# Will this change to a Trainium2 kernel pass its check?

The kernel runs 3 model parts in a row (pe, gru, lumina) on the 8 cores of one Trainium2 chip. It is written with Tile and Bass and kept as a source tree under src/, which a build step joins into one file. The check builds it, runs it in the instruction-level simulator with the race detector on, and compares the outputs with a reference. The source before the change passes.

## The change

~~~diff
--- a/src/gru/section.py
+++ b/src/gru/section.py
@@ -6,7 +6,7 @@
 from src.lumina import load as l_load
 from src.pe import mlp
 FREES = (5, 11, 17, 19)
-FOLDS = ((), (0, 1, 2), (3, 4, 5), (6, 7), (8, 9), (10, 11))
+FOLDS = ((), (0, 1, 2), (3, 4, 5), (6,), (7,), (8,), (9, 10, 11))
 def section(tc, a, t, k, ins, stream, tk, every):
     nc = tc.nc
     s = Sems(tc, "g", own="ho fin", pe="pb pt pr pz pn pe pl dn fm ht bt yr", act="r z n hl da kp y0", dve="y1 dv h t1 t2 zh om on hm yp yl fy y st fi fo hr rs lf lw",
@@ -82,20 +82,19 @@
         s.yl.wait(nc.vector, 1)
         ln.stats(nc, t, s, t["gyl"][:, :])
         out.add_early(nc, a, t, s)
-        down_e(nc, a, t, s, e, 5)
+        down_e(nc, a, t, s, e, 6)
         ln.mix(nc, a, t, k, s, 2)
         ln.unmix(nc, a, t, s, 2)
         ln.rstd(nc, t, k, s)
         ln.normalize_first(nc, t, s)
-        down_e(nc, a, t, s, e, 5)
+        down_e(nc, a, t, s, e, 7)
         ln.transpose(nc, a, t, k, s, t["lh1"], 2, 3)
         ln.store(nc, a, t, s, t["hn_own"][:, :, :], 2, 3)
         down_e(nc, a, t, s, e, mlp.M)
         s.z.wait(nc.tensor, c.STEPS)
         s.dn.up(mlp.spread_e(nc, a, t, stream, tk))
         s.bt.up(fold.biases(nc, a, t, stream, tk))
-        s.yp.wait(nc.tensor, 2)
-        warm(nc, a, t, 6)
+        fold.projections(nc, t, s, stream, tk, FOLDS[-1])
         s.dn.wait(nc.vector, len(FREES) + 1)
         mlp.finish_e(nc, a, t, s)
         s.bt.wait(nc.vector, 1)
--- a/src/lumina/ln.py
+++ b/src/lumina/ln.py
@@ -1,6 +1,7 @@
 from concourse import mybir
 from src.common import norm
 from src.lumina import config as c
+AF = mybir.ActivationFunctionType
 ALU = mybir.AluOpType
 def stats(nc, t, s, x):
     v = nc.vector
@@ -20,6 +21,11 @@
 def rstd(nc, t, k, s):
     s.fo.wait(nc.gpsimd, s.fo.count())
     s.rp.up(norm.rstd(nc, t["lmv"][:, 1:2], t["lmv"][:, 2:3], k.mhalf[:, 0:1], c.EPS, s.rv, -1.0))
+def rstd_on_act(nc, t, k, s):
+    mv = t["lmv"]
+    s.fo.wait(nc.scalar, s.fo.count())
+    s.rl.wait(nc.scalar, s.rl.up(nc.scalar.activation(mv[:, 2:3], mv[:, 1:2], AF.Ln, scale=-1.0, bias=k.eps6[:, 0:1])))
+    s.rp.up(nc.scalar.activation(mv[:, 2:3], mv[:, 2:3], AF.Exp, scale=-0.5))
 def normalize_first(nc, t, s):
     s.rp.wait(nc.vector, s.rp.count())
     s.hr.up(norm.normalize(nc, t["lh1"][:, :], t["gyl"][:, :], t["lmv"][:, 0:1], t["lmv"][:, 2:3]))
--- a/src/lumina/sections.py
+++ b/src/lumina/sections.py
@@ -9,10 +9,10 @@
     with tc.tile_critical(name="lumina_attention", done=done):
         for j in range(3):
             qkv.project(nc, a, t, s, j)
-        for u in range(2):
-            qkv.values(nc, a, t, s, u)
         qkv.means_and_turns(nc, a, t, k, s, (0, 1))
+        qkv.values(nc, a, t, s, 0)
         qkv.means_and_turns(nc, a, t, k, s, (2,))
+        qkv.values(nc, a, t, s, 1)
         for h in range(3):
             attention.scores(nc, a, t, s, h)
         for h in range(3):
@@ -34,15 +34,15 @@
         qkv.spread(nc, t, s)
         for j in range(3):
             qkv.scale_square(nc, t, s, j)
+        qkv.turn(nc, a, t, s, (0, 1))
+        qkv.turn(nc, a, t, s, (2,))
         for u in range(2):
             qkv.store_values(nc, a, t, s, u)
-        qkv.turn(nc, a, t, s, (0, 1))
-        qkv.turn(nc, a, t, s, (2,))
         attention.divide(nc, a, t, s)
         close(nc, a, s, done, "dve act pe", [(s.sd, ["lsend"])])
 def project(tc, a, t, k, ins, stream, tk):
     nc = tc.nc
-    s = Sems(tc, "lo", own="ho fin", pe="pj fm ht", dve="rb m4 xt xm st fi fo hs hr", pool="rv rp")
+    s = Sems(tc, "lo", own="ho fin", pe="pj fm ht", act="rl rp", dve="rb m4 xt xm st fi fo hs hr")
     done = {}
     a.used.clear()
     with tc.tile_critical(name="lumina_projection", done=done):
@@ -54,12 +54,12 @@
         ln.stats(nc, t, s, t["lxm"][:, :])
         ln.mix(nc, a, t, k, s, 2)
         ln.unmix(nc, a, t, s, 2)
-        ln.rstd(nc, t, k, s)
+        ln.rstd_on_act(nc, t, k, s)
         ln.normalize_second(nc, t, s)
         ln.transpose(nc, a, t, k, s, t["lh2"], 4, 3)
         ln.store(nc, a, t, s, t["lh2_own"][:, :, :], 4, 3)
         warm(nc, a, t, 20)
-        close(nc, a, s, done, "dve pe pool", [(s.ho, ["lh2_own"])])
+        close(nc, a, s, done, "dve pe act", [(s.ho, ["lh2_own"])])
 def first_tile(tc, a, t, k, stream, tk):
     nc = tc.nc
     s = Sems(tc, "lm", own="sent hd fin", pe="pg pd", act="sg")
--- a/src/pe/back.py
+++ b/src/pe/back.py
@@ -39,7 +39,8 @@
         ln_m.stats(nc, a, t, s, "g", 1)
         ln_m.aggregate(nc, t, s, "g")
         ln_m.store(nc, a, t, s, nc.vector, "e")
-        ln_m.normalize(nc, t, s, "g")
+        for n in range(2):
+            ln_m.normalize(nc, t, s, "g", n)
         ln_m.store(nc, a, t, s, nc.vector, "g")
         for own in "eg":
             ln_m.rstd(nc, t, k, s, own)
--- a/src/pe/front.py
+++ b/src/pe/front.py
@@ -7,7 +7,7 @@
 def names(op, *numbers):
     return " ".join(f"{op}{n}" for n in numbers)
 LAST = attention.PER * len(attention.BLOCKS)
-PE = """H6 A H8 T0 H8 T1 H5 c0 H3 T2 B K0 c1 T3 Q0 c2 T4 x0 V0 c3 T5 c4 T6 K1 c5 T7 T8 y0 K2 T9 x1 V1 k0 q0
+PE = """H6 A H8 T0 H8 T1 H5 c0 H3 T2 B K0 c1 T3 Q0 c2 T4 x0 V0 c3 T5 c4 T6 K1 c5 T7 T8 y0 x1 K2 T9 V1 k0 q0
         K3 x2 V2a x3 V2b k1 k2 s0 Q1a V3a s1 s2 w0 Q1b k3 s3 w1 V3b y1 q1 s4 w2 V4 w3 s5 w4 s6 w5 Q2a s7 s8 w6 Q2b
         s9 w7 y2 s10 w8 q2 s11 w9
         """ + " ".join(f"s{n + 2} w{n}" for n in range(10, LAST - 2)) + f" w{LAST - 2} w{LAST - 1}"
--- a/src/pe/ln_m.py
+++ b/src/pe/ln_m.py
@@ -43,18 +43,19 @@
     else:
         s.fo.wait(nc.gpsimd, 2)
     s.rs.up(norm.rstd(nc, mv(t, own)[:, 1:2], rs(t, own), k.mhalf[0 : OWN[own], 0:1], c.EPS, s.ve, 1.0 if own == "g" else -1.0))
-def normalize(nc, t, s, own):
+def normalize(nc, t, s, own, n=0):
     s.rs.wait(nc.vector, ORDER[own])
     s.xc.wait(nc.vector, 1 if own == "e" else 3)
-    s.hr.up(norm.normalize(nc, t["h2_" + own][:, :], t["xb_" + own][:, :], mv(t, own)[:, 0:1], rs(t, own)))
+    cols = slice(512 * n, 512 * n + 512)
+    s.hr.up(norm.normalize(nc, t["h2_" + own][:, cols], t["xb_" + own][:, cols], mv(t, own)[:, 0:1], rs(t, own)))
 def transpose(nc, a, t, k, s, own):
     h = t["h2_" + own]
     s.hr.wait(nc.tensor, ORDER[own])
     if own == "g":
         for ch in range(c.K):
-            ps = a.bank_bf(4 + ch // 5, 96, at=128 * (ch % 5))
-            last = nc.tensor.transpose(ps, h[:, 128 * ch : 128 * ch + 128], k.ident[0:96, 0:96])
-            if ch in (4, 7):
+            s.hr.wait(nc.tensor, 2 + ch // 4)
+            last = nc.tensor.transpose(a.bank_bf(4 + ch // 4, 96, at=128 * (ch % 4)), h[:, 128 * ch : 128 * ch + 128], k.ident[0:96, 0:96])
+            if ch % 4 == 3:
                 s.tr.up(last)
     else:
         s.fo.wait(nc.tensor, 1)
@@ -71,10 +72,10 @@
 def store(nc, a, t, s, eng, own):
     on_act = eng is nc.scalar
     s.vec.wait(eng, 1)
-    s.tr.wait(eng, 2 * ORDER[own] if on_act else 2 * ORDER[own] - 1)
+    s.tr.wait(eng, {("e", True): 2, ("e", False): 1, ("g", True): 3, ("g", False): 4}[own, on_act])
     if own == "g":
-        for ch in range(5, 8) if on_act else range(5):
-            scale(nc, t, s, eng, ch, t["h2T"][:, ch, 0:96], a.bank_bf(4 + ch // 5, 96, at=128 * (ch % 5)))
+        for ch in range(4) if on_act else range(4, 8):
+            scale(nc, t, s, eng, ch, t["h2T"][:, ch, 0:96], a.bank_bf(4 + ch // 4, 96, at=128 * (ch % 4)))
     else:
         for j in range(2, 4) if on_act else range(2):
             for f in range(2):
~~~

## Review

The change touches src/gru/section.py, src/lumina/ln.py, src/lumina/sections.py, src/pe/back.py, src/pe/front.py and src/pe/ln_m.py. Which files does src/ hold, so that the memory, semaphores and helpers behind these edits can be located?

~~~text
$ wc -l src/*
     1 src/NAME
   206 src/build.py
    50 src/common/arena.py
    15 src/common/attend.py
    51 src/common/consts.py
    22 src/common/exchange.py
    18 src/common/first.py
    17 src/common/norm.py
     4 src/common/order.py
    13 src/common/rope.py
    45 src/common/sems.py
    25 src/common/stream.py
    15 src/common/turns.py
     4 src/common/warm.py
     4 src/gru/config.py
    51 src/gru/drive.py
    29 src/gru/load.py
    48 src/gru/out.py
    27 src/gru/plan.py
    79 src/gru/recur.py
   108 src/gru/section.py
    40 src/lumina/attention.py
    34 src/lumina/attention_true_max.py
    26 src/lumina/bound.py
     6 src/lumina/config.py
    36 src/lumina/fold.py
    41 src/lumina/ln.py
    41 src/lumina/load.py
    51 src/lumina/mlp.py
    41 src/lumina/mod.py
    10 src/lumina/out.py
    75 src/lumina/plan.py
    28 src/lumina/proj.py
    68 src/lumina/qkv.py
   107 src/lumina/sections.py
    20 src/lumina/tables.py
     8 src/main.py
    94 src/pe/attention.py
    50 src/pe/attention_true_max.py
    50 src/pe/back.py
     9 src/pe/config.py
   119 src/pe/front.py
    70 src/pe/ln_a.py
    94 src/pe/ln_m.py
    41 src/pe/load.py
    67 src/pe/mlp.py
    45 src/pe/mlp_section.py
    11 src/pe/out.py
    66 src/pe/plan.py
    40 src/pe/proj.py
   122 src/pe/qkv.py
    72 src/schedule.py
  2414 total
~~~

The listing shows 2414 lines, with src/pe/ln_m.py at 94 lines. In src/pe/ln_m.py, which semaphores do stats, aggregate, normalize, transpose and store raise and wait on, and in what counts, before the change?

~~~text
$ cat -n src/pe/ln_m.py | sed -n '1,80p'
1	from concourse import mybir
2	from src.common import norm
3	from src.pe import config as c
4	from src.pe.proj import OWN, READY, place
5	AF = mybir.ActivationFunctionType
6	ALU = mybir.AluOpType
7	SLOT = {"g": 10, "e": 11}
8	ORDER = {"e": 1, "g": 2}
9	def vectors(nc, a, t, k, s, stream, tk):
10	    for ticket in tk["vec"]:
11	        stream.need(nc.tensor, ticket)
12	    s.vt.up(nc.tensor.transpose(a.bank_bf(3, 64, at=64), t["vrow"][:, :], k.ident[0:64, 0:64]))
13	def store_vectors(nc, a, t, s):
14	    s.vt.wait(nc.scalar, 1)
15	    s.vec.up(nc.scalar.copy(t["vec"][:, :], a.bank_bf(3, 64, at=64)))
16	def mv(t, own):
17	    return t["mv"][0 : OWN[own], SLOT[own], :]
18	def rs(t, own):
19	    return t["rs"][0 : OWN[own], SLOT[own] : SLOT[own] + 1]
20	def stats(nc, a, t, s, own, n=0):
21	    s.pj.wait(nc.vector, READY[own, n])
22	    raw = t["raw"][0 : OWN[own], SLOT[own] - 10, 6 * n : 6 * n + 6]
23	    s.st.up(nc.vector.bn_stats(out=raw, in_=place(a, own, n)))
24	def aggregate(nc, t, s, own):
25	    parts = 2 if own == "g" else 1
26	    s.st.wait(nc.vector, READY[own, parts - 1])
27	    s.ag.up(nc.vector.bn_aggr(out=mv(t, own), in_=t["raw"][0 : OWN[own], SLOT[own] - 10, 0 : 6 * parts]))
28	    if own == "e":
29	        s.ag.wait(nc.vector, 1)
30	        s.fi.up(norm.fold_in(nc, mv(t, "e")))
31	def fold_mix(nc, a, t, k, s):
32	    s.fi.wait(nc.tensor, 1)
33	    s.vec.wait(nc.tensor, 1)
34	    s.fm.up(norm.fold_mix(nc, a.bank(3, 2), k.mix2, mv(t, "e")))
35	def fold_out(nc, a, t, s):
36	    s.fm.wait(nc.vector, 1)
37	    s.fo.up(nc.vector.tensor_copy(mv(t, "e"), a.bank(3, 2)))
38	    s.fo.wait(nc.vector, 1)
39	    s.fo.up(norm.fold_out(nc, mv(t, "e")))
40	def rstd(nc, t, k, s, own):
41	    if own == "g":
42	        s.ag.wait(nc.gpsimd, 2)
43	    else:
44	        s.fo.wait(nc.gpsimd, 2)
45	    s.rs.up(norm.rstd(nc, mv(t, own)[:, 1:2], rs(t, own), k.mhalf[0 : OWN[own], 0:1], c.EPS, s.ve, 1.0 if own == "g" else -1.0))
46	def normalize(nc, t, s, own):
47	    s.rs.wait(nc.vector, ORDER[own])
48	    s.xc.wait(nc.vector, 1 if own == "e" else 3)
49	    s.hr.up(norm.normalize(nc, t["h2_" + own][:, :], t["xb_" + own][:, :], mv(t, own)[:, 0:1], rs(t, own)))
50	def transpose(nc, a, t, k, s, own):
51	    h = t["h2_" + own]
52	    s.hr.wait(nc.tensor, ORDER[own])
53	    if own == "g":
54	        for ch in range(c.K):
55	            ps = a.bank_bf(4 + ch // 5, 96, at=128 * (ch % 5))
56	            last = nc.tensor.transpose(ps, h[:, 128 * ch : 128 * ch + 128], k.ident[0:96, 0:96])
57	            if ch in (4, 7):
58	                s.tr.up(last)
59	    else:
60	        s.fo.wait(nc.tensor, 1)
61	        for j in range(4):
62	            last = nc.tensor.transpose(a.bank_bf(3 - j // 2, 128, at=128 * (j % 2)), h[:, 128 * j : 128 * j + 128], k.ident)
63	            if j % 2:
64	                s.tr.up(last)
65	def scale(nc, t, s, eng, ch, out, ps):
66	    g, b = t["vec"][:, ch : ch + 1], t["vec"][:, 8 + ch : 9 + ch]
67	    if eng is nc.scalar:
68	        s.h2.up(eng.activation(out, ps, AF.Identity, bias=b, scale=g))
69	    else:
70	        s.h2.up(eng.tensor_scalar(out, ps, g, b, ALU.mult, ALU.add))
71	def store(nc, a, t, s, eng, own):
72	    on_act = eng is nc.scalar
73	    s.vec.wait(eng, 1)
74	    s.tr.wait(eng, 2 * ORDER[own] if on_act else 2 * ORDER[own] - 1)
75	    if own == "g":
76	        for ch in range(5, 8) if on_act else range(5):
77	            scale(nc, t, s, eng, ch, t["h2T"][:, ch, 0:96], a.bank_bf(4 + ch // 5, 96, at=128 * (ch % 5)))
78	    else:
79	        for j in range(2, 4) if on_act else range(2):
80	            for f in range(2):
~~~

The listing shows src/pe/back.py at 50 lines, calling the layer norm edited by the change. In which order does the section in src/pe/back.py issue the calls on each engine, and which semaphores does it own?

~~~text
$ cat -n src/pe/back.py | sed -n '1,50p'
1	from src.common.sems import Sems, close
2	from src.common.warm import warm
3	from src.lumina import load as l_load
4	from src.lumina import mod
5	from src.pe import ln_m, load, proj
6	def section(tc, a, t, k, ins, stream, tk):
7	    nc = tc.nc
8	    s = Sems(tc, "pb", own="h2 mv fin", pe="vt mb pj fm tr xr sd", act="vec xc", dve="pp wo st ag fi fo hr", pool="ve rs")
9	    done = {}
10	    a.used.clear()
11	    with tc.tile_critical(name="pe_back", done=done):
12	        mod.product(nc, a, t, s, stream, tk, range(12))
13	        mod.bias(nc, a, t, s, stream, tk)
14	        ln_m.vectors(nc, a, t, k, s, stream, tk)
15	        proj.seed(nc, a, t, k, s)
16	        proj.project(nc, a, t, s, "e")
17	        proj.project(nc, a, t, s, "g", 0)
18	        ln_m.fold_mix(nc, a, t, k, s)
19	        proj.project(nc, a, t, s, "g", 1)
20	        ln_m.turn_residual(nc, a, t, k, s, 0)
21	        ln_m.transpose(nc, a, t, k, s, "e")
22	        ln_m.turn_residual(nc, a, t, k, s, 1)
23	        ln_m.transpose(nc, a, t, k, s, "g")
24	        warm(nc, a, t, 4, 0)
25	        ln_m.store_vectors(nc, a, t, s)
26	        mod.store(nc, a, t, s)
27	        proj.keep(nc, a, t, s, "e")
28	        for n in range(2):
29	            proj.keep(nc, a, t, s, "g", n)
30	        for own in "eg":
31	            ln_m.store(nc, a, t, s, nc.scalar, own)
32	        proj.prepare(nc, t, s, stream, tk)
33	        proj.fold_scale(nc, t, s, stream, tk)
34	        ln_m.stats(nc, a, t, s, "e")
35	        ln_m.aggregate(nc, t, s, "e")
36	        ln_m.stats(nc, a, t, s, "g", 0)
37	        ln_m.fold_out(nc, a, t, s)
38	        ln_m.normalize(nc, t, s, "e")
39	        ln_m.stats(nc, a, t, s, "g", 1)
40	        ln_m.aggregate(nc, t, s, "g")
41	        ln_m.store(nc, a, t, s, nc.vector, "e")
42	        ln_m.normalize(nc, t, s, "g")
43	        ln_m.store(nc, a, t, s, nc.vector, "g")
44	        for own in "eg":
45	            ln_m.rstd(nc, t, k, s, own)
46	        s.sd.wait(nc.sync, 1)
47	        tk["w_down"] = load.down(nc, t, ins, stream, range(6)) + tk["w_down"]
48	        s.pj.wait(nc.sync, 3)
49	        tk |= l_load.gains(nc, t, ins, stream)
50	        close(nc, a, s, done, "dve act pe pool", [(s.mv, ["modv", 3])], most=s.h2)
~~~

back.py line 8 puts hr on dve and tr on pe, and vec and xc on act; the hazard there is the hr and tr counts for "g". The change also adds rstd_on_act to src/lumina/ln.py, which reads lmv on ACT and takes the place of rstd in lumina_projection. Which semaphores guard lmv in that file, and what do the existing functions wait for before they read columns 1 and 2?

~~~text
$ cat -n src/lumina/ln.py | sed -n '1,41p'
1	from concourse import mybir
2	from src.common import norm
3	from src.lumina import config as c
4	ALU = mybir.AluOpType
5	def stats(nc, t, s, x):
6	    v = nc.vector
7	    s.st.up(v.bn_stats(out=t["lraw"][:, 0:6], in_=x))
8	    s.st.wait(v, s.st.count())
9	    s.st.up(v.bn_aggr(out=t["lmv"][:, 0:2], in_=t["lraw"][:, 0:6]))
10	    s.st.wait(v, s.st.count())
11	    s.fi.up(norm.fold_in(nc, t["lmv"][:, 0:2]))
12	def mix(nc, a, t, k, s, bank):
13	    s.fi.wait(nc.tensor, s.fi.count())
14	    s.fm.up(norm.fold_mix(nc, a.bank(bank, 2), k.mix4, t["lmv"][:, 0:2]))
15	def unmix(nc, a, t, s, bank):
16	    s.fm.wait(nc.vector, s.fm.count())
17	    s.fo.up(nc.vector.tensor_copy(t["lmv"][:, 0:2], a.bank(bank, 2)))
18	    s.fo.wait(nc.vector, s.fo.count())
19	    s.fo.up(norm.fold_out(nc, t["lmv"][:, 0:2]))
20	def rstd(nc, t, k, s):
21	    s.fo.wait(nc.gpsimd, s.fo.count())
22	    s.rp.up(norm.rstd(nc, t["lmv"][:, 1:2], t["lmv"][:, 2:3], k.mhalf[:, 0:1], c.EPS, s.rv, -1.0))
23	def normalize_first(nc, t, s):
24	    s.rp.wait(nc.vector, s.rp.count())
25	    s.hr.up(norm.normalize(nc, t["lh1"][:, :], t["gyl"][:, :], t["lmv"][:, 0:1], t["lmv"][:, 2:3]))
26	def normalize_second(nc, t, s):
27	    v = nc.vector
28	    s.hs.up(v.scalar_tensor_tensor(t["lmodh"][:, :], t["lxm"][:, :], t["lmv"][:, 0:1], t["mod4"][:, :], ALU.subtract, ALU.mult))
29	    s.rp.wait(v, s.rp.count())
30	    s.hs.wait(v, 1)
31	    s.hr.up(v.scalar_tensor_tensor(t["lh2"][:, :], t["lmodh"][:, :], t["lmv"][:, 2:3], t["mod3"][:, :], ALU.mult, ALU.add))
32	def transpose(nc, a, t, k, s, h, groups, bank):
33	    s.hr.wait(nc.tensor, s.hr.count())
34	    w = 32 * groups
35	    for j in range(3):
36	        last = nc.tensor.transpose(a.bank_bf(bank, w, at=w * j), h[0:w, 128 * j : 128 * j + 128], k.ident[0:w, 0:w])
37	    s.ht.up(last)
38	def store(nc, a, t, s, out, groups, bank):
39	    s.ht.wait(nc.vector, s.ht.count())
40	    src = a.bank_bf(bank, 96 * groups).rearrange("p (j g i) -> p j g i", j=3, g=groups)
41	    s.ho.up(nc.vector.tensor_copy(out.rearrange("p (g j) i -> p j g i", j=3), src))
~~~

The order swaps in src/lumina/sections.py concern the calls values, means_and_turns, store_values and turn of src/lumina/qkv.py. Which banks and semaphores does each of these use?

~~~text
$ cat -n src/lumina/qkv.py | sed -n '1,68p'
1	from concourse import mybir
2	from src.lumina import config as c
3	AF = mybir.ActivationFunctionType
4	ALU = mybir.AluOpType
5	TILES = (((0, 128, 0),), ((192, 128, 0),), ((128, 64, 0), (320, 64, 64)))
6	def spread(nc, t, s):
7	    s.h2.up(nc.vector.tensor_copy(t["hn2"][:, :, :].rearrange("p q (s i) -> p s q i", s=8), t["hn_all"][:, :, :, :]))
8	def project(nc, a, t, s, j):
9	    for at, m, p in TILES[j]:
10	        out = a.bank(j, 256, rows=slice(p, p + m)).rearrange("p (s i) -> p s i", s=8)
11	        for q in range(c.K1):
12	            last = nc.tensor.matmul(out, lhsT=t["lwqkv"][:, q, at : at + m], rhs=t["hn_all"][:, :, q, :], start=q == 0, stop=q == c.K1 - 1)
13	    s.pj.up(last)
14	def values(nc, a, t, s, u):
15	    s.h2.wait(nc.tensor, 1)
16	    ps = a.bank(3 + u, 192)
17	    for q in range(c.K1):
18	        nc.tensor.matmul(ps, lhsT=t["hn2"][:, q, 128 * u : 128 * u + 128], rhs=t["lwqkv"][:, q, 384:576], start=q == 0, stop=False)
19	    s.pv.up(nc.tensor.matmul(ps, lhsT=t["ones"][0:1, :], rhs=t["lbv"][:, :], start=False, stop=True))
20	def store_values(nc, a, t, s, u):
21	    s.pv.wait(nc.vector, u + 1)
22	    s.on.wait(nc.vector, 1)
23	    out = t["lV"][:, u, :].rearrange("p (x d) -> p x d", x=5)[:, 0::2, :]
24	    s.vs.up(nc.vector.tensor_copy(out, a.bank(3 + u, 192).rearrange("p (h d) -> p h d", h=3)))
25	def add_bias(nc, a, t, s, j):
26	    s.pj.wait(nc.scalar, j + 1)
27	    s.q0.up(nc.scalar.activation(t["lq0"][:, j, :], a.bank(j, 256), AF.Identity, bias=t["lbias"][:, j : j + 1]))
28	def scale_square(nc, t, s, j):
29	    s.q0.wait(nc.vector, j + 1)
30	    q = t["lq0"][:, j, :]
31	    s.sq.up(nc.vector.tensor_tensor(out=t["lsq"][:, j, :], in0=q, in1=q, op=ALU.mult))
32	    s.qg.up(nc.vector.tensor_scalar(t["lqg"][:, j, :], q, t["lgv"][:, j : j + 1], None, ALU.mult))
33	def means_and_turns(nc, a, t, k, s, js):
34	    n = len(js)
35	    s.sq.wait(nc.tensor, js[-1] + 1)
36	    s.qg.wait(nc.tensor, js[-1] + 1)
37	    cols = lambda x: t[x][:, js[0] : js[-1] + 1, :].rearrange("p j q -> p (j q)")
38	    nc.tensor.matmul(a.bank(5 if n == 2 else 6, 256 * n), lhsT=k.head_mean, rhs=cols("lsq"), start=True, stop=True, skip_group_check=True)
39	    rot = a.bank(7, 512) if n == 2 else a.bank(6, 256, at=256)
40	    s.ms.up(nc.tensor.matmul(rot, lhsT=k.rot, rhs=cols("lqg"), start=True, stop=True, skip_group_check=True))
41	def root(nc, a, t, k, s, js):
42	    n, i = len(js), 1 if len(js) == 2 else 2
43	    s.ms.wait(nc.scalar, i)
44	    out = t["lrs"][:, js[0] : js[-1] + 1, :].rearrange("p j q -> p (j q)")
45	    tmp = t["lln"][:, 256 * js[0] : 256 * (js[-1] + 1)]
46	    s.lr.up(nc.scalar.activation(tmp, a.bank(5 if n == 2 else 6, 256 * n), AF.Ln, bias=k.eps6[:, 0:1]))
47	    s.lr.wait(nc.scalar, s.lr.count())
48	    s.rs.up(nc.scalar.activation(out, tmp, AF.Exp, scale=-0.5))
49	def turn(nc, a, t, s, js):
50	    v, n, i = nc.vector, len(js), 1 if len(js) == 2 else 2
51	    js = slice(js[0], js[-1] + 1)
52	    rot = (a.bank(7, 512) if n == 2 else a.bank(6, 256, at=256)).rearrange("p (j q) -> p j q", j=n)
53	    sin, cos = (t[x][:, :].unsqueeze(1).broadcast_to([128, n, 256]) for x in ("sinL", "cosL"))
54	    s.ms.wait(v, i)
55	    if n == 1:
56	        s.lr.wait(v, 2)
57	    s.tt.up(v.tensor_tensor(out=t["ltmp"][:, js, :], in0=rot, in1=sin, op=ALU.mult))
58	    out = t["lrope"][:, js, :]
59	    s.tt.up(v.tensor_tensor(out=out, in0=t["lqg"][:, js, :], in1=cos, op=ALU.mult))
60	    s.tt.wait(v, s.tt.count())
61	    s.tt.up(v.tensor_tensor(out=out, in0=out, in1=t["ltmp"][:, js, :], op=ALU.add))
62	    s.rs.wait(v, i)
63	    s.tt.wait(v, s.tt.count())
64	    if n == 2:
65	        s.ro.up(v.tensor_tensor(out=out, in0=out, in1=t["lrs"][:, js, :], op=ALU.mult))
66	    else:
67	        for dst, p in ((t["lrope"][0:64, 2, :], slice(0, 64)), (t["lk2"][:, :], slice(64, 128))):
68	            s.ro.up(v.tensor_tensor(out=dst, in0=t["lrope"][p, 2, :], in1=t["lrs"][p, 2, :], op=ALU.mult))
~~~

The change passes FOLDS[-1] to fold.projections in src/gru/section.py with a different set of chunks. How does src/lumina/fold.py use the chunk numbers, banks and semaphores?

~~~text
$ cat -n src/lumina/fold.py | sed -n '1,36p'
1	from concourse import mybir
2	from src.lumina import config as c
3	ALU = mybir.AluOpType
4	BIASES = ((0, 0, 128, 0), (1, 192, 128, 0), (2, 128, 64, 0), (2, 320, 64, 64))
5	def head_vectors(nc, a, t, k, s, stream, tk):
6	    for ticket in tk["lg"]:
7	        stream.need(nc.tensor, ticket)
8	    s.gt.up(nc.tensor.transpose(a.bank_bf(0, 4, at=160)[:, 0:3], t["lgrow"][:, :], k.ident[0:3, 0:3]))
9	def biases(nc, a, t, stream, tk):
10	    for ticket in tk["lqkv"]:
11	        stream.need(nc.tensor, ticket)
12	    for col, at, m, p in BIASES:
13	        for ch in range(c.K):
14	            nc.tensor.matmul(a.bank(4, 1, rows=slice(p, p + m), at=100 + col), lhsT=t["lwraw"][:, ch, at : at + m], rhs=t["modb"][:, ch : ch + 1], start=ch == 0, stop=ch == c.K - 1, skip_group_check=True)
15	    for ch in range(c.K):
16	        last = nc.tensor.matmul(a.bank(4, 192, rows=slice(0, 1), at=256), lhsT=t["modb"][:, ch : ch + 1], rhs=t["lwraw"][:, ch, 384:576], start=ch == 0, stop=ch == c.K - 1, skip_group_check=True)
17	    return last
18	def store_gains(nc, a, t, s):
19	    s.gt.wait(nc.vector, 1)
20	    nc.vector.tensor_copy(t["lgv"][:, 0:3], a.bank_bf(0, 4, at=160)[:, 0:3])
21	def store(nc, a, t):
22	    nc.vector.tensor_copy(t["lbias"][:, 0:3], a.bank(4, 3, at=100))
23	    return nc.vector.tensor_copy(t["lbv"][:, :], a.bank(4, 192, rows=slice(0, 1), at=256))
24	def projections(nc, t, s, stream, tk, steps):
25	    v = nc.vector
26	    for ticket in tk["lqkv"]:
27	        stream.need(v, ticket)
28	    for step in steps:
29	        q, out = step % c.K1, t["lwqkv"][:, step % c.K1, :]
30	        if step < c.K1:
31	            s.lf.up(v.tensor_scalar(out, t["lwraw"][:, q, :], t["scaleT"][:, 12 + q : 13 + q], None, ALU.mult))
32	        elif step < 2 * c.K1:
33	            s.lf.wait(v, q + 1)
34	            last = v.scalar_tensor_tensor(out, t["lwraw"][:, 6 + q, :], t["scaleT"][:, 18 + q : 19 + q], out, ALU.mult, ALU.add)
35	            if step == 2 * c.K1 - 1:
36	                s.lw.up(last)
~~~

src/lumina/qkv.py line 24 reads banks 3 and 4 in store_values, which the change moves behind both turn calls. Does src/lumina/attention.py write those banks, or read lV, behind a ro wait alone?

~~~text
$ cat -n src/lumina/attention.py | sed -n '1,40p'
1	from concourse import mybir
2	from src.common import attend
3	AF = mybir.ActivationFunctionType
4	def heads(t):
5	    r = t["lrope"]
6	    return (r[0:64, 0, :], r[0:64, 1, :]), (r[64:128, 0, :], r[64:128, 1, :]), (r[0:64, 2, :], t["lk2"][:, :])
7	def scores(nc, a, t, s, h):
8	    s.ro.wait(nc.tensor, 1 if h < 2 else 3)
9	    q, keys = heads(t)[h]
10	    for u in range(2):
11	        last = nc.tensor.matmul(a.bank(h, 256, at=256 * u), lhsT=keys[:, 128 * u : 128 * u + 128], rhs=q, start=True, stop=True)
12	    if h:
13	        s.st2.up(last)
14	def exponentials(nc, a, t, s, i):
15	    s.st2.wait(nc.scalar, i + 1)
16	    src, hs = (a.bank(0, 1024), slice(0, 2)) if i == 0 else (a.bank(2), slice(2, 3))
17	    s.ex.up(nc.scalar.activation(t["lP"][:, hs, :, :].rearrange("p h u q -> p (h u q)"), src, AF.Exp, bias=t["lsb"][:, 1:2], scale=t["lsb"][:, 0:1]))
18	def weigh(nc, a, t, s, h):
19	    s.ex.wait(nc.tensor, 1 if h < 2 else 2)
20	    s.vs.wait(nc.tensor, 2)
21	    at = (0, 64, 192)[h]
22	    for u in range(2):
23	        last = nc.tensor.matmul(a.bank(3 + h // 2, 256, at=256 * (h % 2)), lhsT=t["lV"][:, u, at : at + 128], rhs=t["lP"][:, h, u, :], start=u == 0 and h != 1, stop=u == 1, skip_group_check=True)
24	    if h:
25	        s.po.up(last)
26	OUT = ((3, 0, slice(0, 64), slice(64, 128), 0), (3, 256, slice(64, 128), slice(0, 64), 0), (4, 0, slice(64, 128), slice(0, 64), 1))
27	def invert(nc, a, t, s):
28	    for i, hs in enumerate(((0, 1), (2,))):
29	        s.po.wait(nc.scalar, i + 1)
30	        for h in hs:
31	            bank, at, p, sums, slot = OUT[h]
32	            s.ln.up(attend.log_sums(nc, a.bank(bank, 256, rows=sums, at=at), t["lrc"][p, slot, :]))
33	        s.ln.wait(nc.scalar, s.ln.count())
34	        rc = t["lrc"][:, 0, :] if i == 0 else t["lrc"][64:128, 1, :]
35	        s.rc.up(attend.inverse(nc, rc))
36	def divide(nc, a, t, s):
37	    for h, (bank, at, p, _, slot) in enumerate(OUT):
38	        s.rc.wait(nc.vector, 1 if h < 2 else 2)
39	        cut = lambda x: x.rearrange("p (r i) -> p r i", r=8)
40	        s.sd.up(attend.weigh(nc, t["lsend"][p, :, slot, :], cut(a.bank(bank, 256, rows=p, at=at)), cut(t["lrc"][p, slot, :])))
~~~

attention.py lines 9 to 11 write banks 0 to 2 for scores, and lines 18 to 23 wait for vs 2 before writing banks 3 and 4, which closes that hazard. Still open: ms no longer implies that values has read hn2. In src/lumina/plan.py, do ltmp, lrope, lk2, lln or lrs share bytes with hn2, lwqkv or lbv?

~~~text
$ cat -n src/lumina/plan.py | sed -n '1,75p'
1	from src.common.arena import BF, F32, I32
2	EARLY = {
3	    "w_mod": ("A", 0, (128, 12, 1152), BF),
4	    "modv": ("D", 14336, (65, 384), F32),
5	    "bmod": ("D", 64512, (65, 384), BF),
6	    "lvrow": ("D", 18688, (12, 128), BF),
7	    "condb": ("D", 18944, (128, 12), BF),
8	    "lwraw": ("C", 0, (128, 12, 576), BF),
9	    "lgrow": ("C", 13824, (3, 128), BF),
10	    "lcs": ("C", 14080, (128, 2, 2, 32), BF),
11	    "lcsdup": ("C", 14336, (128, 2, 2, 128), BF),
12	    "modrow": ("C", 15360, (72, 128), F32),
13	    "cosL": ("C", 15872, (128, 256), BF),
14	    "sinL": ("D", 18944, (128, 256), BF),
15	    "modT": ("D", 15104, (128, 72), F32),
16	    "scaleT": ("D", 15392, (128, 72), F32),
17	    "modb": ("D", 15680, (128, 72), BF),
18	    "lbias": ("D", 3904, (128, 16), F32),
19	    "lgv": ("D", 3968, (128, 4), F32),
20	    "lraw": ("D", 4000, (128, 12), F32),
21	    "lmv": ("D", 4064, (128, 4), F32),
22	    "lbv": ("D", 64512, (1, 192), BF),
23	    "lgp": ("D", 64256, (1, 128), BF),
24	    "lgs": ("D", 3008, (1, 4), BF),
25	    "lsb": ("D", 2944, (128, 4), F32),
26	    "lflag": ("D", 2976, (1, 1), I32),
27	    "lwqkv": ("D", 31744, (128, 6, 576), BF),
28	}
29	PLAN = {
30	    "lw_oa": ("A", 0, (128, 8, 1536), BF),
31	    "lw_ob": ("A", 24576, (128, 4, 1536), BF),
32	    "lw_gate": ("B", 0, (128, 12, 512), BF),
33	    "lw_up": ("B", 12288, (128, 12, 512), BF),
34	    "lw_down": ("A", 36864, (128, 4, 1536), BF),
35	    "mod2": ("D", 4096, (128, 384), F32),
36	    "mod3": ("D", 5632, (128, 384), F32),
37	    "mod4": ("D", 7168, (128, 384), F32),
38	    "mod5": ("D", 8704, (128, 384), F32),
39	    "lt32": ("D", 10240, (128, 384), F32),
40	    "lxm": ("D", 11776, (128, 384), F32),
41	    "lh1": ("D", 15872, (128, 384), BF),
42	    "hn_own": ("A", 36864, (128, 6, 32), BF),
43	    "hn_all": ("D", 22528, (128, 8, 6, 32), BF),
44	    "hn2": ("A", 37248, (128, 6, 256), BF),
45	    "lqg": ("A", 40320, (128, 3, 256), BF),
46	    "lsq": ("A", 41856, (128, 3, 256), BF),
47	    "lq0": ("A", 43392, (128, 3, 256), BF),
48	    "lrs": ("A", 44928, (128, 3, 256), BF),
49	    "ltmp": ("A", 46464, (128, 3, 256), BF),
50	    "lrope": ("A", 48000, (128, 3, 256), BF),
51	    "lk2": ("A", 49536, (64, 256), BF),
52	    "lV": ("A", 50048, (128, 2, 320), BF),
53	    "lP": ("A", 51328, (128, 3, 2, 256), BF),
54	    "lln": ("A", 60416, (128, 768), F32),
55	    "lnmx": ("A", 54400, (128, 4), BF),
56	    "lnmT": ("A", 54432, (128, 256), BF),
57	    "lrc": ("A", 54944, (128, 3, 256), F32),
58	    "lsend": ("A", 58016, (128, 8, 2, 32), BF),
59	    "lrecv": ("A", 59040, (128, 8, 2, 32), BF),
60	    "lrb": ("A", 60064, (128, 4, 32), BF),
61	    "lmodh": ("B", 27648, (128, 384), F32),
62	    "lh2": ("B", 29184, (128, 384), BF),
63	    "lh2_own": ("B", 29952, (128, 12, 32), BF),
64	    "lh2_all": ("B", 30720, (128, 8, 12, 32), BF),
65	    "lsg": ("B", 36864, (128, 4, 256), F32),
66	    "lhid": ("B", 40960, (128, 4, 256), BF),
67	    "lps0": ("B", 43008, (128, 1536), BF),
68	    "lps1": ("B", 46080, (128, 1536), BF),
69	    "lpr0": ("B", 49152, (128, 1536), BF),
70	    "lpr1": ("B", 52224, (128, 1536), BF),
71	    "lout0": ("B", 55296, (128, 1536), BF),
72	    "lout1": ("B", 58368, (128, 1536), BF),
73	    "ly0": ("B", 64512, (128, 384), BF),
74	    "ly1": ("B", 62464, (128, 384), BF),
75	}
~~~

The offsets answer no for values: hn2 spans 37248 to 40320 in A, lqg starts at 40320, lrs, ltmp, lrope, lk2 and lln lie behind it in A, lwqkv and lbv lie in D. Next hazard is rstd_on_act: where over src/ are activation table sets preloaded, and where are eps6 and EPS set?

~~~text
$ grep -rnE 'preload_act_table_set|eps6|EPS|rstd' src
src/pe/config.py:4:EPS = 1e-5
src/pe/config.py:8:STEPS, SEQ = 6, 16
src/pe/front.py:91:                ln_a.rstd(nc, t, k, s, i)
src/pe/front.py:104:        nc.scalar.preload_act_table_set("natural_log_exp_and_others")
src/pe/ln_m.py:40:def rstd(nc, t, k, s, own):
src/pe/ln_m.py:45:    s.rs.up(norm.rstd(nc, mv(t, own)[:, 1:2], rs(t, own), k.mhalf[0 : OWN[own], 0:1], c.EPS, s.ve, 1.0 if own == "g" else -1.0))
src/pe/ln_a.py:53:def rstd(nc, t, k, s, i):
src/pe/ln_a.py:55:    s.rs.up(norm.rstd(nc, t["mv"][:, i, 1:2], t["rs"][:, i : i + 1], k.mhalf[:, 0:1], c.EPS, s.ve))
src/pe/back.py:45:            ln_m.rstd(nc, t, k, s, own)
src/pe/load.py:19:    g = ins["pe_x"][c.FIRST :, :].rearrange("(t s) d -> t s d", t=c.STEPS)
src/pe/load.py:20:    for s in range(c.STEPS):
src/gru/drive.py:10:    s.se.up(nc.vector.tensor_copy(t["gsel"][0:96, :, 0:16], k.ident[0:96, 0:96].rearrange("p (t i) -> p t i", t=c.STEPS)))
src/gru/recur.py:58:    if n < c.STEPS:
src/gru/recur.py:70:        if n < c.STEPS:
src/gru/section.py:31:        for step in range(c.STEPS):
src/gru/section.py:34:            if step + 1 < c.STEPS:
src/gru/section.py:42:            if step + 1 < c.STEPS:
src/gru/section.py:45:            down_e(nc, a, t, s, e, 2 if step + 1 < c.STEPS else 0)
src/gru/section.py:51:        for step in range(c.STEPS):
src/gru/section.py:75:        for step in range(c.STEPS):
src/gru/section.py:88:        ln.rstd(nc, t, k, s)
src/gru/section.py:94:        s.z.wait(nc.tensor, c.STEPS)
src/gru/config.py:1:D, STEPS, SEQ = 768, 6, 16
src/gru/out.py:16:    s.hm.wait(nc.tensor, c.STEPS + 1)
src/gru/out.py:17:    s.hl.wait(nc.tensor, 2 * c.STEPS + 2)
src/gru/out.py:18:    s.r.wait(nc.tensor, c.STEPS)
src/gru/out.py:41:    return nc.dram_tensor("y1_all", [c.STEPS * 128, c.D], BF)
src/gru/out.py:43:    rows = buf[:, :].rearrange("(t r i) f -> r t i f", t=c.STEPS, r=8)
src/common/norm.py:9:def rstd(nc, var, out, mhalf, eps, sem, sign=1.0):
src/common/consts.py:30:        return self.t[{"eps6": "eps"}.get(name, name)]
src/lumina/config.py:5:EPS = 1e-6
src/lumina/sections.py:23:        nc.scalar.preload_act_table_set("natural_log_exp_and_others")
src/lumina/sections.py:57:        ln.rstd(nc, t, k, s)
src/lumina/ln.py:20:def rstd(nc, t, k, s):
src/lumina/ln.py:22:    s.rp.up(norm.rstd(nc, t["lmv"][:, 1:2], t["lmv"][:, 2:3], k.mhalf[:, 0:1], c.EPS, s.rv, -1.0))
src/lumina/qkv.py:46:    s.lr.up(nc.scalar.activation(tmp, a.bank(5 if n == 2 else 6, 256 * n), AF.Ln, bias=k.eps6[:, 0:1]))
~~~

The grep showed two preloads of natural_log_exp_and_others, front.py line 104 and sections.py line 23; eps6 is the tile eps at consts.py line 30, its value not shown, while lumina EPS is 1e-6. For the GRU change: what are down_e and the closing lines 81 to 108?

~~~text
$ cat -n src/gru/section.py | sed -n '78,108p'
78	            if step == 3:
79	                out.residuals(nc, t, s, stream, tk)
80	            fold.projections(nc, t, s, stream, tk, FOLDS[step])
81	        out.add_last(nc, a, t, s)
82	        s.yl.wait(nc.vector, 1)
83	        ln.stats(nc, t, s, t["gyl"][:, :])
84	        out.add_early(nc, a, t, s)
85	        down_e(nc, a, t, s, e, 5)
86	        ln.mix(nc, a, t, k, s, 2)
87	        ln.unmix(nc, a, t, s, 2)
88	        ln.rstd(nc, t, k, s)
89	        ln.normalize_first(nc, t, s)
90	        down_e(nc, a, t, s, e, 5)
91	        ln.transpose(nc, a, t, k, s, t["lh1"], 2, 3)
92	        ln.store(nc, a, t, s, t["hn_own"][:, :, :], 2, 3)
93	        down_e(nc, a, t, s, e, mlp.M)
94	        s.z.wait(nc.tensor, c.STEPS)
95	        s.dn.up(mlp.spread_e(nc, a, t, stream, tk))
96	        s.bt.up(fold.biases(nc, a, t, stream, tk))
97	        s.yp.wait(nc.tensor, 2)
98	        warm(nc, a, t, 6)
99	        s.dn.wait(nc.vector, len(FREES) + 1)
100	        mlp.finish_e(nc, a, t, s)
101	        s.bt.wait(nc.vector, 1)
102	        fold.store(nc, a, t)
103	        close(nc, a, s, done, "dve act pe pool", [(s.ho, ["hn_own"])], [every])
104	def down_e(nc, a, t, s, steps, n):
105	    for _, i in zip(range(n), steps):
106	        last = mlp.down_e(nc, a, t, i)
107	        if i in FREES:
108	            s.dn.up(last)
~~~

section.py lines 93 to 102 show PE finishing down_e, spread_e and biases before the removed yp wait. Folds 9 to 11 now read lwraw and scaleT later: they move behind add_last, stats, unmix, normalize_first and store on DVE. Which bytes of areas C and D do gyl and the other GRU tiles occupy in src/gru/plan.py, against lwraw in C and scaleT in D?

~~~text
$ cat -n src/gru/plan.py | sed -n '1,27p'
1	from src.common.arena import BF, F32
2	PLAN = {
3	    "w_in": ("B", 0, (128, 6, 2304), BF),
4	    "w_back": ("B", 27648, (128, 6, 2304), BF),
5	    "gw_o": ("B", 55296, (128, 6, 768), BF),
6	    "gtr": ("D", 27136, (128, 6, 64), BF),
7	    "gb_ol": ("D", 27904, (128, 384), BF),
8	    "gxT": ("D", 38656, (128, 8, 96), BF),
9	    "gsel": ("D", 40192, (97, 6, 32), BF),
10	    "gdrz": ("D", 55296, (97, 1536), BF),
11	    "gdn": ("D", 25600, (97, 768), BF),
12	    "gh": ("D", 40960, (128, 192), F32),
13	    "gh0": ("D", 41728, (128, 192), BF),
14	    "gzh": ("D", 42112, (128, 192), BF),
15	    "gon": ("D", 42496, (128, 192), BF),
16	    "ghT": ("D", 43008, (128, 6, 6, 32), BF),
17	    "gr": ("D", 45312, (128, 192), F32),
18	    "gz": ("D", 46080, (128, 192), F32),
19	    "gt": ("D", 49152, (128, 192), F32),
20	    "gn": ("D", 49920, (128, 192), F32),
21	    "glast": ("D", 50688, (128, 6, 32), BF),
22	    "gb_o": ("D", 51200, (64, 768), BF),
23	    "gom": ("D", 58368, (128, 192), F32),
24	    "gyp": ("D", 61440, (64, 768), BF),
25	    "gxl": ("D", 62976, (128, 384), BF),
26	    "gyl": ("D", 14336, (128, 384), BF),
27	}
~~~

For rstd_on_act and warm: which value does eps hold, and which bank does warm write, in src/common?

~~~text
$ grep -rnE 'eps|def warm|a\.bank|def need|seen|memset|used' src/common
src/common/norm.py:9:def rstd(nc, var, out, mhalf, eps, sem, sign=1.0):
src/common/norm.py:11:        first = nc.gpsimd.tensor_scalar(out, var, eps, None, ALU.add)
src/common/norm.py:13:        first = nc.gpsimd.tensor_scalar(out, var, sign, eps, ALU.mult, ALU.add)
src/common/warm.py:1:def warm(nc, a, t, n, bank=7, times=4):
src/common/warm.py:4:        nc.tensor.matmul(a.bank(bank, 128 * times).rearrange("p (n c) -> p n c", n=times), lhsT=t["ones"][:, :], rhs=ones, start=True, stop=True)
src/common/arena.py:10:    def __init__(self, used):
src/common/arena.py:12:        self.used = used
src/common/arena.py:14:        self.used.add(name)
src/common/arena.py:23:        self.used = set()
src/common/arena.py:24:        self.t = Tensors(self.used)
src/common/arena.py:38:        self.used.add(i // 2)
src/common/arena.py:49:        names = [n for n in self.used if n not in but]
src/common/stream.py:6:        self.seen = {}
src/common/stream.py:20:    def need(self, engine, ticket):
src/common/stream.py:23:        if value > self.seen.get(key, 0):
src/common/stream.py:25:            self.seen[key] = value
src/common/consts.py:12:    "eps": ("D", 2880, (128, 8), F32),
src/common/consts.py:20:        nc.gpsimd.memset(i32[:, :], 0.0)
src/common/consts.py:23:        nc.vector.memset(t["mhalf"][:, :], -0.5)
src/common/consts.py:24:        nc.vector.memset(t["eps"][:, :], 1e-6)
src/common/consts.py:30:        return self.t[{"eps6": "eps"}.get(name, name)]
src/common/consts.py:34:            nc.vector.memset(self.head_mean[64 * i : 64 * i + 64, 64 - 64 * i : 128 - 64 * i], 0.0)
src/common/consts.py:35:            nc.vector.memset(self.head_mean[64 * i : 64 * i + 64, 64 * i : 64 * i + 64], 1.0 / 64)
src/common/consts.py:41:            v.memset(pick[:, 0:32], 0.0)
src/common/turns.py:1:def steps(program):
src/common/turns.py:7:        self.programs = {e: list(steps(p)) for e, p in programs.items()}
src/common/sems.py:6:        self.seen = {}
src/common/sems.py:19:        if value > self.base and value > self.seen.get(key, 0):
src/common/sems.py:21:            self.seen[key] = value
~~~

The grep gave eps as 1e-6 (consts.py line 24) and bank 7 as warm's default. No hazard fires on the lines read; exchange code, table-set handling and tile ordering were not opened. Does the changed kernel pass?

## Verdict

1. pe_back: normalize "g" is halved, so hr runs 1, 2, 3. transpose waits 2 + ch // 4; tr 3 follows bank 4, tr 4 bank 5. ACT stores chunks 0-3 behind 3, DVE 4-7 behind 4. Both halves keep xc 3 and rs 2.
2. attend: ms no longer implies values. hn2 (A 37248-40320) shares no bytes with ltmp, lrope, lk2 or lln. scores uses banks 0-2; weigh waits vs 2 before banks 3 and 4.
3. GRU: FOLDS covers 0-11, the last tuple after the loop. Writes before it (gyl 14336-15104, lh1 from 15872) miss scaleT (15392-15680) and lwraw. The removed yp wait preceded warm in bank 7, also removed.
4. lumina_projection: Ln(-x + 1e-6), then Exp(-0.5) equals the old rstd; fo, rl and rp order it.
5. The heaviest risk is ordering across sections: close names DVE, PE and ACT. The tile ordering itself was not read and likely holds.

Forecast: passes.

## The check

~~~text
tile_stack_pe_gru_lumina.py: 50 modules, 2266 lines
Relative error of output 0 in the simulator: 3.136e-03
Relative error of output 1 in the simulator: 4.564e-03
Relative error of output 2 in the simulator: 5.012e-03
1 passed
~~~

## What the pass rests on

The changed kernel passed, with relative errors up to 5.012e-03. Before the change store_values stood ahead of turn on DVE, so ro also covered it; now store_values follows both turns, leaving vs 2 at attention.py line 20. Does the check fail when that wait alone is removed?

The vs wait in weigh of src/lumina/attention.py holds PE until store_values on DVE has copied banks 3 and 4 into lV. In the changed order DVE runs both turns first, so ro, st2 and ex 1 can be reached before that copy. Without the wait, weigh on PE reads lV and writes bank 3 with nothing ordering it against the DVE write of lV and the DVE read of bank 3. The race detector should likely report this pair.

~~~diff
--- a/src/lumina/attention.py
+++ b/src/lumina/attention.py
@@ -17,7 +17,6 @@
     s.ex.up(nc.scalar.activation(t["lP"][:, hs, :, :].rearrange("p h u q -> p (h u q)"), src, AF.Exp, bias=t["lsb"][:, 1:2], scale=t["lsb"][:, 0:1]))
 def weigh(nc, a, t, s, h):
     s.ex.wait(nc.tensor, 1 if h < 2 else 2)
-    s.vs.wait(nc.tensor, 2)
     at = (0, 64, 192)[h]
     for u in range(2):
         last = nc.tensor.matmul(a.bank(3 + h // 2, 256, at=256 * (h % 2)), lhsT=t["lV"][:, u, at : at + 128], rhs=t["lP"][:, h, u, :], start=u == 0 and h != 1, stop=u == 1, skip_group_check=True)
~~~

Data race: the race detector likely stops the run with a RaceCondition between weigh's matmul on PE and store_values' copy on DVE, over lV or bank 3.

~~~text
tile_stack_pe_gru_lumina.py: 50 modules, 2265 lines
E   concourse.bass_interp.WorkerRaceCondition: Worker process crashed during simulation: 1 (exit code 1), 2 (exit code 1), 3 (exit code 1), 4 (exit code 1), 5 (exit code 1), 6 (exit code 1), 7 (exit code 1), 8 (exit code 1)
E   Worker 1 raised bass_rust.RaceCondition: Single-core race (core 0)
E   READ(timed_kernel/lV_240) without proper synchronization with prior op WRITE(timed_kernel/lV_240) which is DVE instruction #301, but this READ is only synchronized with DVE instructions through #300.
E   Prior Instruction I-4673 : DVE TensorCopy wait:S[pe_1]>=11 out=[dt.bfloat16@timed_kernel/lV_240_set:[[640, 128], [128, 3], [1, 64]]] in=[dt.float32@banks23_set+512:[[1024, 128], [1, 192]]]  update:S[dve_2]++1 layer=timed_kernel
E   Current Instruction I-4583 :  PE Matmult wait:S[act_3]>=22 out=[dt.float32@banks23_set+512:[[1024, 128], [1, 256]]] in=[dt.bfloat16@timed_kernel/lP_241_set:[[1536, 128], [1, 256]], dt.bfloat16@timed_kernel/lV_240_set:[[640, 128], [1, 128]]] start_tensor_calc=True stop_tensor_calc=False tile_size=(128, 128) tile_position=(0, 0)  layer=timed_kernel
E   Prior WRITE AP: PhysicalAccessPattern(ap=[[640, 128], [128, 3], [1, 64]], offset=0, dtype=dt.bfloat16, dynamic_ap_info=None, memref='timed_kernel/lV_240', memsetref='timed_kernel/lV_240_set', shape_register=None, bass_ap=None)
E   Current READ AP: PhysicalAccessPattern(ap=[[640, 128], [1, 128]], offset=0, dtype=dt.bfloat16, dynamic_ap_info=None, memref='timed_kernel/lV_240', memsetref='timed_kernel/lV_240_set', shape_register=None, bass_ap=None)
E   Shadow view of prior WRITE:2221
E   Shadow view of current READ:2225
E   Prior Instruction Traceback:
E     File "test_sim_stack_pe_gru_lumina.py", line 1161, in test_tile_stack_pe_gru_lumina
E       _rtest()
E     File "test_sim_stack_pe_gru_lumina.py", line 867, in test_tile_stack_pe_gru_lumina
E       _ret = tile_stack_pe_gru_lumina_kernel(tc, ins, outs)
E     File "src/main.py:8, in tile_stack_pe_gru_lumina_kernel
E       schedule__run(tc, ins, outs)
E     File "src/schedule.py:57, in schedule__run
E       common_exchange__scatter(tc, [(t["lrecv"][:, :, :, :], t["lsend"][:, :, :, :])], "R p S n i -> S p R n i", before_heads)
E     File "src/common/exchange.py:6, in common_exchange__scatter
E       made = body()
E     File "src/schedule.py:55, in before_heads
E       lumina_sections__attend(tc, a, t, k, ins, stream, tk)
E     File "src/lumina/sections.py:40, in lumina_sections__attend
E       lumina_qkv__store_values(nc, a, t, s, u)
E     File "src/lumina/qkv.py:24, in lumina_qkv__store_values
E       s.vs.up(nc.vector.tensor_copy(out, a.bank(3 + u, 192).rearrange("p (h d) -> p h d", h=3)))
E   Current Instruction Traceback:
E     File "test_sim_stack_pe_gru_lumina.py", line 1161, in test_tile_stack_pe_gru_lumina
E       _rtest()
E     File "test_sim_stack_pe_gru_lumina.py", line 867, in test_tile_stack_pe_gru_lumina
E       _ret = tile_stack_pe_gru_lumina_kernel(tc, ins, outs)
E     File "src/main.py:8, in tile_stack_pe_gru_lumina_kernel
E       schedule__run(tc, ins, outs)
E     File "src/schedule.py:57, in schedule__run
E       common_exchange__scatter(tc, [(t["lrecv"][:, :, :, :], t["lsend"][:, :, :, :])], "R p S n i -> S p R n i", before_heads)
E     File "src/common/exchange.py:6, in common_exchange__scatter
E       made = body()
E     File "src/schedule.py:55, in before_heads
E       lumina_sections__attend(tc, a, t, k, ins, stream, tk)
E     File "src/lumina/sections.py:19, in lumina_sections__attend
...
E     File "src/lumina/attention.py:22, in lumina_attention__weigh
E       last = nc.tensor.matmul(a.bank(3 + h // 2, 256, at=256 * (h % 2)), lhsT=t["lV"][:, u, at : at + 128], rhs=t["lP"][:, h, u, :], start=u == 0 and h != 1, stop=u == 1, skip_group_check=True)
E   caused by RuntimeError: in instruction I-4583: OpDebugInfo(OpDebugInfoData { op_name: None, tensorizer_id: None, filename: Some("tile_stack_pe_gru_lumina.py"), lineno: Some(1007), bass_funcname: Some("lumina_attention__weigh"), kernel_name: Some("test_tile_stack_pe_gru_lumina:timed_kernel"), 
E   (The other workers' errors are in this exception's `raised`, and on stderr.)
1 failed
~~~

## Why

In src/lumina/sections.py the change puts both store_values calls on DVE behind the two turn calls, so the ro counts that scores waits for no longer come after the copies into lV. What still orders weigh's reads of lV on PE is its wait for vs 2 (src/lumina/attention.py, line 20), since store_values raises vs once per copy. The changed kernel passed; with that wait alone removed, worker 1 raised RaceCondition: weigh's matmul read lV, synchronized with DVE only through instruction #300, while the copy was #301. The runs do not isolate the PE order of values or the edits to pe_back, the front order, the GRU folds or rstd_on_act. To carry away: weigh reads lV behind vs, the count raised by the copies themselves, and in the changed order the kernel held with that wait and raced without it.

Read before the verdict: src/pe/ln_m.py:1-80, src/pe/back.py:1-50, src/lumina/ln.py:1-41, src/lumina/qkv.py:1-68, src/lumina/fold.py:1-36, src/lumina/attention.py:1-40, src/lumina/plan.py:1-75, src/gru/section.py:78-108, src/gru/plan.py:1-27.
